# Will this change to a Trainium2 kernel pass its check?

The kernel runs 3 model parts in a row (vith, stable3, phimoe) on the 8 cores of one Trainium2 chip. It is written with Tile and Bass and kept as a source tree under src/, which a build step joins into one file. The check builds it, runs it in the instruction-level simulator with the race detector on, and compares the outputs with a reference. The source before the change passes.

## The change

~~~diff
--- a/src/common/attention.py
+++ b/src/common/attention.py
@@ -8,11 +8,10 @@
     heads: int
     scale: float
     causal: bool
-def prepare(k, qk, v, heads):
-    nc = k.nc
-    nc.gpsimd.memset(qk[64:128, :, :], 0.0)
-    nc.gpsimd.memset(qk[TOP : TOP + 1, heads:, :], 1.0)
-    nc.gpsimd.memset(v[:, :, :, E : E + 1], 1.0)
+def prepare(engine, qk, v, heads):
+    engine.memset(qk[64:128, :, :], 0.0)
+    engine.memset(qk[TOP : TOP + 1, heads:, :], 1.0)
+    engine.memset(v[:, :, :, E : E + 1], 1.0)
 def keys_of(c, tile):
     return (tile + 1) * 128 if c.causal else c.tokens
 def maxima(k, c, b, qk):
--- a/src/phimoe/plan.py
+++ b/src/phimoe/plan.py
@@ -2,7 +2,7 @@
 BUFS = [
     ("p.w_gate", c.CHUNKS * 2 * c.F * 2, "v.attn", "p.up", 1),
     ("p.w_up", c.CHUNKS * 2 * c.F * 2, "v.mlp0", "p.up", 1),
-    ("p.w_down", c.KD * c.D * 2, "s.two", "p.up", 1),
+    ("p.w_down", c.KD * c.D * 2, "p.up", "p.up", 1),
     ("p.cols16", 2 * c.CHUNKS * 2, "start", "v.qkv", 1),
     ("p.cols", 2 * c.CHUNKS * 4, "start", "p.up", 1),
     ("p.gates16", 4 * 2, "start", "p.up", 1),
--- a/src/phimoe/sparse.py
+++ b/src/phimoe/sparse.py
@@ -6,28 +6,33 @@
 TILES += [(1, q, slice(0, 128), slice(128 * q - 448, 128 * q - 320)) for q in range(4, 7)]
 def scaled(k, out, ps, m):
     gain, bias = k["p.cols"][:, 0, m : m + 1], k["p.cols"][:, 1, m : m + 1]
-    if m % 3 == 2:
+    if m % 9 in (1, 3, 5, 7):
         k.nc.scalar.activation(out, ps, ACT.Identity, bias=bias, scale=gain)
     else:
         k.nc.vector.tensor_scalar(out, ps, gain, bias, op0=ALU.mult, op1=ALU.add)
-def picked(k):
+def picked(k, out):
     h, take = k["p.h"][:].rearrange("p j (q m) -> p j m q", m=c.CHUNKS), k["p.take"]
-    out = k.sb("p.picked", [128, c.CHUNKS, N])
     for q in range(0, c.CHUNKS, 4):
-        ps = k.ps("mid", [128, 4, N])
+        ps = k.ps("wide", [128, 4, N])
         for m in range(q, q + 4):
             for j in range(2):
                 k.nc.tensor.matmul(ps[:, m - q, :], lhsT=h[:, j, m, :], rhs=take[:, j, :], start=j == 0, stop=j == 1)
         for m in range(q, q + 4):
             scaled(k, out[:, m, :], ps[:, m - q, :], m)
-    return out
-def hidden(k, x):
+        yield range(q, q + 4)
+def hidden(k):
     nc = k.nc
+    x = k.sb("p.picked", [128, c.CHUNKS, N])
     both = [k.ps("mid", [128, c.KD, c.SLOTS]) for _ in range(2)]
-    for ps, w in zip(both, (k["p.w_gate"], k["p.w_up"])):
-        for e, q, part, cols in TILES:
-            for m in range(c.CHUNKS):
-                nc.tensor.matmul(ps[part, q, :], lhsT=w[:, e, m, cols], rhs=x[:, m, e * c.SLOTS : (e + 1) * c.SLOTS], start=m == 0, stop=m == c.CHUNKS - 1)
+    ahead = picked(k, x)
+    chunks = next(ahead)
+    while chunks is not None:
+        more = next(ahead, None)
+        for m in chunks:
+            for ps, w in zip(both, (k["p.w_gate"], k["p.w_up"])):
+                for i, (e, q, part, cols) in enumerate(TILES):
+                    nc.tensor.matmul(ps[part, q, :], lhsT=w[:, e, m, cols], rhs=x[:, m, e * c.SLOTS : (e + 1) * c.SLOTS], start=m == 0 and i == 0, stop=m == c.CHUNKS - 1, skip_group_check=True)
+        chunks = more
     silu, hid = k.sb("p.silu", [128, c.KD, c.SLOTS], F32), k.sb("p.hidden", [128, c.KD, c.SLOTS])
     nc.scalar.activation(silu[:], both[0][:], ACT.Silu)
     nc.vector.tensor_tensor(hid[:], both[1][:], silu[:], op=ALU.mult)
@@ -54,5 +59,5 @@
             nc.tensor.matmul(ps[:].rearrange("p s f -> p (s f)"), lhsT=give[:, j, :], rhs=rows[:, q * 512 : (q + 1) * 512], start=True, stop=True)
             (nc.scalar.copy if q % 2 else nc.vector.tensor_copy)(part[:, 2 * q : 2 * q + 2, j, :], ps[:])
 def run(k):
-    spread(k, down(k, hidden(k, picked(k))))
+    spread(k, down(k, hidden(k)))
 
--- a/src/schedule.py
+++ b/src/schedule.py
@@ -1,3 +1,4 @@
+from src.common.ctx import ACT
 from src.common.order import chain, run, take, weave
 from src.common.vectors import Vectors
 from src.phimoe import dense as p_dense
@@ -54,7 +55,7 @@
         if t < 6:
             v_qkv.project(k, t)
         if t:
-            v_qkv.add_bias(k, t - 1)
+            v_qkv.collect(k, t - 1)
         if t < 4:
             v_ln.normed(k, t + 2)
             v_ln.turned(k, t + 2)
@@ -62,6 +63,8 @@
             v_qkv.turn(k, t - 1)
         if t < 3:
             v_ln.statistics(k, t + 3)
+        if t == 3:
+            k.nc.scalar.preload_act_table(ACT.Exp)
     s_load.angles(k)
     p_load.vectors(k)
 def vith_attention(k):
@@ -71,6 +74,7 @@
     run(take(top, 2))
     k.vectors.turn()
     run(top)
+    v_fold.up(k)
     bias = s_fold.bias(k)
     weave(v_attn.weights(k, 1), v_attn.maxima(k, 2))
     run(take(bias, 1), v_attn.mix(k, 1))
@@ -78,10 +82,9 @@
     run(take(bias, 2), v_attn.mix(k, 2))
     v_ln.residual(k)
     weave(v_attn.weights(k, 0), take(bias, 6))
-    run(v_attn.mix(k, 0), p_select.prepare(k))
+    run(v_attn.mix(k, 0))
     return bias
 def vith_out(k, bias):
-    v_fold.up(k)
     run(v_out.project(k, 1))
     second = v_out.project(k, 2)
     run(take(second, 1))
@@ -89,8 +92,9 @@
     last = v_out.project(k, 0)
     run(take(last, 1))
     weave(last, v_out.normed(k, 2), take(bias, 5))
-    weave(v_out.normed(k, 0), (bias, 2), v_fold.up_gains(k))
+    weave(v_out.normed(k, 0), (bias, 2), (v_fold.up_gains(k), 2), p_select.prepare(k))
 def vith_mlp(k):
+    k.nc.scalar.preload_act_table(ACT.Gelu_apprx_tanh)
     s_fold.begin(k)
     fold = s_fold.chunks(k)
     weave((chain(v_mlp.up(k, 1), v_mlp.down(k, 1)), 2), take(fold, 5))
@@ -110,9 +114,10 @@
 def stable3_projections(k, up):
     s_qkv.begin(k)
     weave(s_qkv.run(k, 0), take(up, 5))
+    k.nc.scalar.preload_act_table(ACT.Exp)
     second = s_qkv.run(k, 1)
-    weave(s_attn.maxima(k, 0), take(second, 2), take(up, 3))
-    weave(s_attn.weights(k, 0), take(second, 2))
+    weave(s_attn.maxima(k, 0), take(second, 5), take(up, 3))
+    weave(s_attn.weights(k, 0), take(second, 3))
     run(s_attn.mix(k, 0), up)
     weave(second, v_finish.rows(k, 1), v_finish.rows(k, 2))
     run(v_finish.total(k, 0))
@@ -121,16 +126,14 @@
     k.sb("s.y", [128, 4, 320])
     for b in range(2):
         s_load.residual(k, b)
-    down = k.stream.pieces(*p_load.down(k))
-    weave(s_attn.maxima(k, 1), take(down, 5))
-    weave(s_attn.weights(k, 1), take(down, 5))
-    run(s_attn.mix(k, 1))
-    weave(s_out.run(k, 0), down)
+    run(s_attn.maxima(k, 1), s_attn.weights(k, 1), s_attn.mix(k, 1))
+    run(s_out.run(k, 0))
     p_norm.send(k)
     run(v_finish.rows(k, 0), s_out.run(k, 1))
-    v_finish.store(k)
     p_norm.run(k)
     p_norm.residual(k)
+    k.stream.load(*p_load.down(k))
+    v_finish.store(k)
     s_out.store(k)
 def phimoe(k):
     k.sb("p.part", [128, 8, 2, 256])
--- a/src/stable3/qkv.py
+++ b/src/stable3/qkv.py
@@ -3,7 +3,7 @@
 from src.stable3 import config as c
 from src.stable3 import ln
 def begin(k):
-    attention.prepare(k, k.sb("s.qk", [128, 2 * c.HEADS, c.TOKENS]), k.sb("s.val", [128, 4, c.HEADS, attention.V]), c.HEADS)
+    attention.prepare(k.nc.gpsimd, k.sb("s.qk", [128, 2 * c.HEADS, c.TOKENS]), k.sb("s.val", [128, 4, c.HEADS, attention.V]), c.HEADS)
 def turn(k, t, src, bias, rows):
     nc = k.nc
     cs, n = k["s.cs"], c.ROT
@@ -30,7 +30,8 @@
         for i in range(2):
             for m in range(c.CHUNKS):
                 k.pe = nc.tensor.matmul(ps[:, i, 0:480], lhsT=h[:, m, j * 128 : (j + 1) * 128], rhs=w[:, m, i, :], start=m == 0, stop=m == c.CHUNKS - 1)
-            yield
+                if m % 4 == 3:
+                    yield
         rows = k.sb("s.rows", [128, 2, c.HEADS, c.E])
         src = slots(ps[:])
         turn(k, t, src[:, :, 0 : c.HEADS], bias[:, :, 0 : c.HEADS], rows)
--- a/src/vith/fold.py
+++ b/src/vith/fold.py
@@ -8,11 +8,11 @@
         k.nc.vector.tensor_scalar_mul(folded[:, :, m, :], w[:, :, m, :], gain[:, m : m + 1])
 def biases(k):
     nc, w = k.nc, k["v.w_qkv"]
-    ps = k.ps("mid", [128, 3, c.WIDTH])
-    nc.tensor.matmul(ps[:], lhsT=k.consts.ones, rhs=k["v.b_row"][:], start=True, stop=False)
+    ps = k.ps("mid", [1, 3, c.WIDTH])
+    nc.tensor.matmul(ps[:], lhsT=k.consts.ones[:, 0:1], rhs=k["v.b_row"][:], start=True, stop=False)
     for m in range(c.CHUNKS):
-        nc.tensor.matmul(ps[:], lhsT=k["v.ga16"][:, 1, m : m + 1].to_broadcast([128, 128]), rhs=w[:, :, m, :], start=False, stop=m == c.CHUNKS - 1)
-    nc.scalar.copy(k.sb("v.bias", [128, 3, c.WIDTH], F32)[:], ps[:])
+        nc.tensor.matmul(ps[:], lhsT=k["v.ga16"][:, 1, m : m + 1], rhs=w[:, :, m, :], start=False, stop=m == c.CHUNKS - 1)
+    nc.scalar.copy(k.sb("v.bias", [1, 3, c.WIDTH])[:], ps[:])
 def up(k):
     nc, w = k.nc, k["v.w_up"]
     ps = k.ps("small", [128, c.HT])
--- a/src/vith/plan.py
+++ b/src/vith/plan.py
@@ -7,7 +7,7 @@
     ("v.w_down", c.HT * c.D * 2, "start", "v.mlp0", 1),
     ("v.w_fold", 3 * CH * c.WIDTH * 2, "start", "v.qkv", 1),
     ("v.b_row", 3 * c.WIDTH * 2, "start", "v.qkv", 1),
-    ("v.bias", 3 * c.WIDTH * 4, "start", "v.qkv", 1),
+    ("v.bias", 3 * c.WIDTH * 2, "start", "v.qkv", 1),
     ("v.ga16", 2 * CH * 2, "start", "v.qkv", 1),
     ("v.gain", CH * 4, "start", "v.qkv", 1),
     ("v.bup", c.HT * 4, "start", "v.mlp0", 1),
--- a/src/vith/qkv.py
+++ b/src/vith/qkv.py
@@ -3,14 +3,15 @@
 from src.vith import config as c
 def begin(k):
     rows = k.sb("v.rows", [128, 6, 3, c.HEADS, attention.V])
-    attention.prepare(k, k.sb("v.qk", [128, 2 * c.HEADS, c.TOKENS]), rows[:, :, 2], c.HEADS)
+    attention.prepare(k.nc.vector, k.sb("v.qk", [128, 2 * c.HEADS, c.TOKENS]), rows[:, :, 2], c.HEADS)
 def project(k, t):
     nc, w = k.nc, k["v.w_fold"]
     ps = k.t[f"v.ps{t}"] = k.ps("mid", [128, 3, c.HEADS, c.E])
     for m in range(c.CHUNKS):
-        nc.tensor.matmul(ps[:], lhsT=k[f"v.h1{t}"][:, m, :], rhs=w[:, :, m, :], start=m == 0, stop=m == c.CHUNKS - 1)
-def add_bias(k, t):
-    k.nc.vector.tensor_tensor(k["v.rows"][:, t, :, :, 0 : c.E], k[f"v.ps{t}"][:], k["v.bias"][:].rearrange("p s (h e) -> p s h e", e=c.E), op=ALU.add)
+        nc.tensor.matmul(ps[:], lhsT=k[f"v.h1{t}"][:, m, :], rhs=w[:, :, m, :], start=m == 0, stop=False)
+    nc.tensor.matmul(ps[:], lhsT=k.consts.ones, rhs=k["v.bias"][:], start=False, stop=True)
+def collect(k, t):
+    k.nc.scalar.copy(k["v.rows"][:, t, :, :, 0 : c.E], k[f"v.ps{t}"][:])
 def turn(k, t):
     tr = k.ps("mid", [128, 2, c.HEADS, 128], BF)
     for s in range(2):
~~~

## Review

The change alters PSUM accumulation in src/phimoe/sparse.py, the placement of p.w_down, and several engine orders. Which files does the source tree hold?

~~~text
$ wc -l src/*
    1 src/NAME
  206 src/build.py
   55 src/common/arena.py
   74 src/common/attention.py
   24 src/common/consts.py
   31 src/common/ctx.py
   32 src/common/exchange.py
   50 src/common/norm.py
   20 src/common/order.py
   16 src/common/stream.py
   24 src/common/vectors.py
   28 src/main.py
    8 src/phimoe/config.py
   44 src/phimoe/dense.py
   18 src/phimoe/finish.py
   25 src/phimoe/load.py
   37 src/phimoe/norm_in.py
   41 src/phimoe/plan.py
   37 src/phimoe/select.py
   57 src/phimoe/sparse.py
  150 src/schedule.py
   21 src/stable3/attn.py
   11 src/stable3/config.py
   29 src/stable3/fold.py
   16 src/stable3/ln.py
   25 src/stable3/load.py
   26 src/stable3/out.py
   35 src/stable3/plan.py
   45 src/stable3/qkv.py
   11 src/vith/attn.py
   10 src/vith/config.py
   34 src/vith/finish.py
   26 src/vith/fold.py
   21 src/vith/ln_in.py
   29 src/vith/load.py
   27 src/vith/mlp.py
   31 src/vith/out.py
   49 src/vith/plan.py
   19 src/vith/qkv.py
 1443 total
~~~

The listing shows 1443 lines. How does src/phimoe/sparse.py write the PSUM tiles that the changed loops now interleave?

~~~text
$ cat -n src/phimoe/sparse.py | sed -n '1,57p'
1	from src.common.ctx import ACT, ALU, F32
2	from src.phimoe import config as c
3	from src.phimoe.select import N
4	TILES = [(0, q, slice(0, 128), slice(128 * q, 128 * q + 128)) for q in range(3)]
5	TILES += [(0, 3, slice(0, 64), slice(384, 448)), (1, 3, slice(64, 128), slice(0, 64))]
6	TILES += [(1, q, slice(0, 128), slice(128 * q - 448, 128 * q - 320)) for q in range(4, 7)]
7	def scaled(k, out, ps, m):
8	    gain, bias = k["p.cols"][:, 0, m : m + 1], k["p.cols"][:, 1, m : m + 1]
9	    if m % 3 == 2:
10	        k.nc.scalar.activation(out, ps, ACT.Identity, bias=bias, scale=gain)
11	    else:
12	        k.nc.vector.tensor_scalar(out, ps, gain, bias, op0=ALU.mult, op1=ALU.add)
13	def picked(k):
14	    h, take = k["p.h"][:].rearrange("p j (q m) -> p j m q", m=c.CHUNKS), k["p.take"]
15	    out = k.sb("p.picked", [128, c.CHUNKS, N])
16	    for q in range(0, c.CHUNKS, 4):
17	        ps = k.ps("mid", [128, 4, N])
18	        for m in range(q, q + 4):
19	            for j in range(2):
20	                k.nc.tensor.matmul(ps[:, m - q, :], lhsT=h[:, j, m, :], rhs=take[:, j, :], start=j == 0, stop=j == 1)
21	        for m in range(q, q + 4):
22	            scaled(k, out[:, m, :], ps[:, m - q, :], m)
23	    return out
24	def hidden(k, x):
25	    nc = k.nc
26	    both = [k.ps("mid", [128, c.KD, c.SLOTS]) for _ in range(2)]
27	    for ps, w in zip(both, (k["p.w_gate"], k["p.w_up"])):
28	        for e, q, part, cols in TILES:
29	            for m in range(c.CHUNKS):
30	                nc.tensor.matmul(ps[part, q, :], lhsT=w[:, e, m, cols], rhs=x[:, m, e * c.SLOTS : (e + 1) * c.SLOTS], start=m == 0, stop=m == c.CHUNKS - 1)
31	    silu, hid = k.sb("p.silu", [128, c.KD, c.SLOTS], F32), k.sb("p.hidden", [128, c.KD, c.SLOTS])
32	    nc.scalar.activation(silu[:], both[0][:], ACT.Silu)
33	    nc.vector.tensor_tensor(hid[:], both[1][:], silu[:], op=ALU.mult)
34	    return hid
35	def down(k, hid):
36	    nc, w = k.nc, k["p.w_down"]
37	    out = k.sb("p.rows", [128, c.D])
38	    for q in range(0, c.D, 1024):
39	        ps = k.ps("wide", [128, 2, 512])
40	        for i in range(2):
41	            cols = slice(q + 512 * i, q + 512 * i + 512)
42	            for s in range(4):
43	                for e in range(2):
44	                    _, block, part, _ = TILES[4 * e + s]
45	                    nc.tensor.matmul(ps[64 * e : 64 * e + 64, i, :], lhsT=hid[part, block, :], rhs=w[part, block, cols], start=s == 0, stop=s == 3)
46	            (nc.scalar.copy if i else nc.vector.tensor_copy)(out[:, cols], ps[:, i, :])
47	    return out
48	def spread(k, rows):
49	    nc = k.nc
50	    part, give = k["p.part"], k["p.give"]
51	    for j in range(2):
52	        for q in range(4):
53	            ps = k.ps("mid", [128, 2, c.OWN])
54	            nc.tensor.matmul(ps[:].rearrange("p s f -> p (s f)"), lhsT=give[:, j, :], rhs=rows[:, q * 512 : (q + 1) * 512], start=True, stop=True)
55	            (nc.scalar.copy if q % 2 else nc.vector.tensor_copy)(part[:, 2 * q : 2 * q + 2, j, :], ps[:])
56	def run(k):
57	    spread(k, down(k, hidden(k, picked(k))))
~~~

src/phimoe/sparse.py writes seven blocks into each of the two mid tiles of hidden, now with a start flag on the first block alone. What follows in lines 81 to 150 of src/schedule.py, where the p.w_down load moves and preload_act_table calls are added?

~~~text
$ cat -n src/schedule.py | sed -n '81,150p'
81	    run(v_attn.mix(k, 0), p_select.prepare(k))
82	    return bias
83	def vith_out(k, bias):
84	    v_fold.up(k)
85	    run(v_out.project(k, 1))
86	    second = v_out.project(k, 2)
87	    run(take(second, 1))
88	    weave(second, v_out.normed(k, 1))
89	    last = v_out.project(k, 0)
90	    run(take(last, 1))
91	    weave(last, v_out.normed(k, 2), take(bias, 5))
92	    weave(v_out.normed(k, 0), (bias, 2), v_fold.up_gains(k))
93	def vith_mlp(k):
94	    s_fold.begin(k)
95	    fold = s_fold.chunks(k)
96	    weave((chain(v_mlp.up(k, 1), v_mlp.down(k, 1)), 2), take(fold, 5))
97	    p_select.count(k)
98	    weave((v_mlp.up(k, 2), 2), take(fold, 2))
99	    down = v_mlp.down(k, 2)
100	    weave(take(down, 2), take(fold, 1))
101	    run(v_finish.total(k, 1))
102	    weave(down, s_ln.own(k, 0), take(fold, 2))
103	    up = k.stream.pieces(*p_load.inner(k, "up"))
104	    weave(v_mlp.up(k, 0), take(up, 3))
105	    down = v_mlp.down(k, 0)
106	    weave(take(down, 3), take(up, 2))
107	    run(v_finish.total(k, 2))
108	    weave(down, s_ln.own(k, 1), take(up, 1))
109	    return up
110	def stable3_projections(k, up):
111	    s_qkv.begin(k)
112	    weave(s_qkv.run(k, 0), take(up, 5))
113	    second = s_qkv.run(k, 1)
114	    weave(s_attn.maxima(k, 0), take(second, 2), take(up, 3))
115	    weave(s_attn.weights(k, 0), take(second, 2))
116	    run(s_attn.mix(k, 0), up)
117	    weave(second, v_finish.rows(k, 1), v_finish.rows(k, 2))
118	    run(v_finish.total(k, 0))
119	def stable3_output(k):
120	    k.sb("s.res", [128, 4, 320])
121	    k.sb("s.y", [128, 4, 320])
122	    for b in range(2):
123	        s_load.residual(k, b)
124	    down = k.stream.pieces(*p_load.down(k))
125	    weave(s_attn.maxima(k, 1), take(down, 5))
126	    weave(s_attn.weights(k, 1), take(down, 5))
127	    run(s_attn.mix(k, 1))
128	    weave(s_out.run(k, 0), down)
129	    p_norm.send(k)
130	    run(v_finish.rows(k, 0), s_out.run(k, 1))
131	    v_finish.store(k)
132	    p_norm.run(k)
133	    p_norm.residual(k)
134	    s_out.store(k)
135	def phimoe(k):
136	    k.sb("p.part", [128, 8, 2, 256])
137	    with k.tc.If(p_select.crowded(k)) as crowded:
138	        p_dense.run(k)
139	    with crowded.Else():
140	        p_sparse.run(k)
141	    p_finish.send(k)
142	    p_finish.total(k)
143	def run_all(k):
144	    buffers(k)
145	    vith_front(k)
146	    vith_out(k, vith_attention(k))
147	    up = vith_mlp(k)
148	    stable3_projections(k, up)
149	    stable3_output(k)
150	    phimoe(k)
~~~

The pools behind k.sb and k.ps may be opened in the top file. What does src/main.py open and in what order?

~~~text
$ cat -n src/main.py | sed -n '1,28p'
1	from src import schedule
2	from src.common.arena import Arena
3	from src.common import consts, vectors
4	from src.common.ctx import BF, Ctx
5	from src.common.exchange import Exchange
6	from src.common.stream import Stream
7	from src.phimoe import plan as p_plan
8	from src.stable3 import plan as s_plan
9	from src.vith import plan as v_plan
10	ALL = ("core_a", "core_b", "hbm")
11	BANKS = {"wide": (0, 2, 2), "mid": (4, 3, 1), "small": (7, 1, 1)}
12	BUFS = consts.BUFS + vectors.BUFS + v_plan.BUFS + s_plan.BUFS + p_plan.BUFS
13	def input_shard_spec():
14	    col, row = (None, ALL), (ALL, None)
15	    return {
16	        "vith_w_q": col, "vith_w_k": col, "vith_w_v": col, "vith_w_up": col, "vith_w_down": row,
17	        "vith_b_q": (ALL,), "vith_b_k": (ALL,), "vith_b_v": (ALL,), "vith_b_up": (ALL,),
18	        "stable3_w_q": col, "stable3_w_k": col, "stable3_w_v": col, "stable3_w_o": col,
19	        "phimoe_w_gate": (ALL, None, None), "phimoe_w_up": (ALL, None, None), "phimoe_w_down": (ALL, None, None),
20	        "phimoe_gates": col,
21	    }
22	def tile_stack_vith_stable3_phimoe_kernel(tc, ins, outs):
23	    k = Ctx(tc, ins, outs)
24	    k.t["dtype"] = BF
25	    with Arena(tc, schedule.STAGES, BUFS, BANKS) as k.arena:
26	        k.consts, k.exchange, k.stream = consts.Consts(k), Exchange(k), Stream(k)
27	        with tc.manual_schedule():
28	            schedule.run_all(k)
~~~

src/main.py gives wide banks 0 to 3 in two buffers, mid banks 4 to 6, small bank 7. The change weaves p_select.prepare with generators and gives weights. How do take, weave, run and chain in src/common/order.py treat generators and plain results?

~~~text
$ cat -n src/common/order.py | sed -n '1,20p'
1	def run(*stages):
2	    for stage in stages:
3	        for _ in stage:
4	            pass
5	def weave(*stages):
6	    live = [s if isinstance(s, tuple) else (s, 1) for s in stages]
7	    while live:
8	        for stage in list(live):
9	            for _ in range(stage[1]):
10	                if next(stage[0], live) is live:
11	                    live.remove(stage)
12	                    break
13	def chain(*stages):
14	    for stage in stages:
15	        yield from stage
16	def take(stage, steps):
17	    for _ in range(steps):
18	        if next(stage, take) is take:
19	            return
20	        yield
~~~

p_select.prepare moves from a run in vith_attention to a weave in vith_out. Is prepare in src/phimoe/select.py a generator, and what does it use of PSUM and engines?

~~~text
$ cat -n src/phimoe/select.py | sed -n '1,37p'
1	from src.common.ctx import ALU, AX, BF, F32, I32
2	from src.phimoe import config as c
3	N = c.EXPERTS * c.SLOTS
4	def prepare(k):
5	    nc = k.nc
6	    gates, flat = k["p.gates"], k["p.gates"][:].rearrange("p j x -> p (j x)")
7	    mask, mask16 = k.sb("p.mask", [128, 2, c.EXPERTS], F32), k.sb("p.mask16", [128, 2, c.EXPERTS])
8	    nc.vector.tensor_scalar(mask[:].rearrange("p j x -> p (j x)"), flat, 0.0, None, op0=ALU.not_equal)
9	    nc.vector.tensor_copy(mask16[:], mask[:])
10	    ps = k.ps("small", [128, 3, c.EXPERTS])
11	    for j in range(2):
12	        nc.tensor.matmul(ps[:, j, :], lhsT=k.consts.upper[:], rhs=mask16[:, j, :], start=True, stop=j == 0)
13	        if j:
14	            nc.tensor.matmul(ps[:, j, :], lhsT=k.consts.ones_sq[:], rhs=mask16[:, 0, :], start=False, stop=True)
15	    for j in range(2):
16	        nc.tensor.matmul(ps[:, 2, :], lhsT=k.consts.ones_sq[:], rhs=mask16[:, j, :], start=j == 0, stop=j == 1)
17	    yield
18	    pos = k.sb("p.pos", [128, 3, c.EXPERTS], F32)
19	    nc.vector.tensor_copy(pos[:], ps[:])
20	    most = k.sb("p.most", [1, 1], F32)
21	    nc.vector.tensor_reduce(most[:], pos[0:1, 2, :], axis=AX.X, op=ALU.max)
22	    nc.vector.tensor_copy(k.sb("p.count", [1, 1], I32)[:], most[:])
23	    take, give = k.sb("p.take", [128, 2, N]), k.sb("p.give16", [128, 2, N])
24	    for j in range(2):
25	        for x in range(c.EXPERTS):
26	            at = slice(x * c.SLOTS, (x + 1) * c.SLOTS)
27	            for out, scale in ((take, mask), (give, gates)):
28	                nc.vector.tensor_scalar(out[:, j, at], k.consts.count[:, 0 : c.SLOTS], pos[:, j, x : x + 1], scale[:, j, x : x + 1], op0=ALU.is_equal, op1=ALU.mult)
29	    yield
30	    tr = k.ps("mid", [128, 2, 128], BF)
31	    for j in range(2):
32	        nc.tensor.transpose(tr[:, j, :], give[:, j, :], k.consts.eye[:])
33	    nc.vector.tensor_copy(k.sb("p.give", [128, 2, 128])[:], tr[:])
34	def count(k):
35	    k.t["p.tokens"] = k.nc.values_load(k["p.count"][0:1, 0:1], min_val=0, max_val=c.TOKENS)
36	def crowded(k):
37	    return k["p.tokens"] > c.SLOTS
~~~

p_select.prepare allocates the one small bank, yields while its matmul result is unread, then reads it at line 19. The start flag on block 0 alone in hidden depends on what start does to a PSUM bank. Which lines of docs/ describe start, accumulation groups, or the group check?

~~~text
$ grep -rnE 'skip_group_check|start=|start flag|accumulation group|zero region|has_written|pending.zero' docs
(library or docs, not printed)
~~~

Does the bias generator of src/stable3/fold.py, woven beside p_select.prepare by the change, use the small bank too? Which lines of src/ allocate each of wide, mid and small, or call attention.prepare?

~~~text
$ grep -rnE '\.ps\(|prepare\(|norm\.|wide|small' src
src/main.py:11:BANKS = {"wide": (0, 2, 2), "mid": (4, 3, 1), "small": (7, 1, 1)}
src/stable3/attn.py:12:    tr = k.ps("mid", [128, 5, 128], k["dtype"])
src/stable3/fold.py:21:    ps = k.ps("wide", [128, 2, 512])
src/stable3/ln.py:5:    yield from norm.columns(k, "s.ln", n[:], k[f"v.y{b + 1}"][:], c.EPS, c.HALF)
src/stable3/qkv.py:6:    attention.prepare(k, k.sb("s.qk", [128, 2 * c.HEADS, c.TOKENS]), k.sb("s.val", [128, 4, c.HEADS, attention.V]), c.HEADS)
src/stable3/qkv.py:10:    wide = lambda v: v.unsqueeze(1).unsqueeze(1).to_broadcast([128, 2, c.HEADS, v.shape[-1]])
src/stable3/qkv.py:15:    nc.vector.tensor_tensor(a[:, 0], x, wide(cs[:, 0, t].rearrange("p a n -> p (a n)")), op=ALU.mult)
src/stable3/qkv.py:16:    nc.vector.tensor_tensor(a[:, 1, :, :, 0:n], x[:, :, :, n:], wide(cs[:, 1, t, 0]), op=ALU.mult)
src/stable3/qkv.py:17:    nc.vector.tensor_tensor(a[:, 1, :, :, n:], x[:, :, :, 0:n], wide(cs[:, 1, t, 1]), op=ALU.mult)
src/stable3/qkv.py:29:        ps = k.ps("wide", [128, 2, 512])
src/stable3/qkv.py:40:        tr = k.ps("mid", [128, 2, c.HEADS, 128], k["dtype"])
src/stable3/out.py:13:        ps = k.ps("mid", [128, c.OWN])
src/schedule.py:81:    run(v_attn.mix(k, 0), p_select.prepare(k))
src/schedule.py:129:    p_norm.send(k)
src/schedule.py:132:    p_norm.run(k)
src/schedule.py:133:    p_norm.residual(k)
src/common/norm.py:37:    ps = k.ps("small", [128, 2, n])
src/common/norm.py:48:    wide = lambda v: v.unsqueeze(1).to_broadcast([128, m, n])
src/common/norm.py:49:    nc.vector.tensor_tensor(sq[:], x, wide(mean[:, 0, :]), op=ALU.subtract)
src/common/norm.py:50:    nc.vector.tensor_tensor(out, sq[:], wide(rstd[:]), op=ALU.mult)
src/common/ctx.py:31:        return self.arena.ps(tag, shape, dtype)
src/common/consts.py:24:        g.iota(self.count[:], pattern=[[1, 128]], base=1, channel_multiplier=0, allow_small_or_imprecise_dtypes=True)
src/common/vectors.py:16:        ps = k.ps("small", [128, N], BF)
src/common/attention.py:11:def prepare(k, qk, v, heads):
src/common/attention.py:25:            s = k.ps("wide", [128, n])
src/common/attention.py:36:        row = k.ps("small", [128, 2, 2, 128])
src/common/attention.py:48:            s = k.ps("mid", [128, 2, 256])
src/common/attention.py:65:        av = k.ps("small", [128, 2, 2, 128])
src/vith/mlp.py:9:        ps = k.ps("mid", [128, 8, 32])
src/vith/mlp.py:19:        ps = k.ps("mid", [128, 2, 256])
src/vith/ln_in.py:5:    ps = k.ps("wide", [128, c.CHUNKS, 96], BF)
src/vith/ln_in.py:11:    k.t[f"v.ln{t}"] = norm.row_statistics(k, "v.ln", k[f"v.xt{t}"][:], c.EPS, 4)
src/vith/ln_in.py:14:    norm.rows(k, xn[:], k[f"v.xt{t}"][:], *k[f"v.ln{t}"])
src/vith/ln_in.py:16:    ps = k.ps("wide", [128, c.CHUNKS, 128], BF)
src/vith/fold.py:11:    ps = k.ps("mid", [128, 3, c.WIDTH])
src/vith/fold.py:18:    ps = k.ps("small", [128, c.HT])
src/vith/finish.py:7:    ps = k.ps("mid", [128, c.CHUNKS, 32])
src/vith/finish.py:16:    tr = k.ps("wide", [32, c.CHUNKS, 128], BF)
src/vith/qkv.py:6:    attention.prepare(k, k.sb("v.qk", [128, 2 * c.HEADS, c.TOKENS]), rows[:, :, 2], c.HEADS)
src/vith/qkv.py:9:    ps = k.t[f"v.ps{t}"] = k.ps("mid", [128, 3, c.HEADS, c.E])
(57 lines in all)
~~~

Does docs/trainium-docs/memories/02-psum.md list as working blocks 1 to 6 with start false after block 0 cleared the bank?

~~~text
$ cat -n docs/trainium-docs/memories/02-psum.md | sed -n '124,175p'
(library or docs, not printed)
~~~

The bias generator uses wide and not small, and docs/trainium-docs/memories/02-psum.md lists as working a start flag on just the first matmul in a bank and quadrant, if the groups there use disjoint columns and the group check is skipped. src/common/norm.py line 37 does take small, which prepare holds across its yield. Where does norm.columns yield around the allocation and the read of its small tile?

~~~text
$ cat -n src/common/norm.py | sed -n '20,50p'
20	    mv, std = k.sb(f"{tag}.mv", [n, 2], F32), k.sb(f"{tag}.std", [n, 1], F32)
21	    nc.vector.bn_aggr(mv[:], st[:])
22	    nc.vector.tensor_scalar_add(std[:], mv[:, 1:2], eps)
23	    nc.scalar.activation(std[:], std[:], ACT.Sqrt)
24	    return mv, std
25	def rows(k, out, x, mv, std):
26	    k.nc.vector.reciprocal(std[:], std[:])
27	    k.nc.vector.tensor_scalar(out, x, mv[:, 0:1], std[:], op0=ALU.subtract, op1=ALU.mult)
28	def columns(k, tag, out, x, eps, width):
29	    nc = k.nc
30	    _, m, n = x.shape
31	    both = k.sb(f"{tag}.both", [128, 2, n], F32)
32	    sq = k.sb(f"{tag}.sq", [128, m, n], F32)
33	    nc.scalar.activation(sq[:], x, ACT.Square)
34	    nc.vector.tensor_reduce(both[:, 0, :], x.rearrange("p m n -> p n m"), axis=AX.X, op=ALU.add)
35	    nc.vector.tensor_reduce(both[:, 1, :], sq[:].rearrange("p m n -> p n m"), axis=AX.X, op=ALU.add)
36	    yield
37	    ps = k.ps("small", [128, 2, n])
38	    nc.tensor.matmul(ps[:], lhsT=k.consts.ones32[:], rhs=both[:], start=True, stop=True)
39	    mean, var = k.sb(f"{tag}.mean", [128, 2, n], F32), k.sb(f"{tag}.var", [128, n], F32)
40	    nc.vector.tensor_scalar_mul(mean[:], ps[:], 1.0 / width)
41	    nc.vector.tensor_tensor(var[:], mean[:, 0, :], mean[:, 0, :], op=ALU.mult)
42	    nc.vector.tensor_tensor(var[:], mean[:, 1, :], var[:], op=ALU.subtract)
43	    nc.vector.tensor_scalar(var[:], var[:], 0.0, eps, op0=ALU.max, op1=ALU.add)
44	    yield
45	    rstd = k.sb(f"{tag}.rstd", [128, n], F32)
46	    inverse_root(k, tag, rstd[:], var[:])
47	    yield
48	    wide = lambda v: v.unsqueeze(1).to_broadcast([128, m, n])
49	    nc.vector.tensor_tensor(sq[:], x, wide(mean[:, 0, :]), op=ALU.subtract)
50	    nc.vector.tensor_tensor(out, sq[:], wide(rstd[:]), op=ALU.mult)
~~~

At which step does v_out.normed in src/vith/out.py reach that small tile when it is woven with p_select.prepare?

~~~text
$ cat -n src/vith/out.py | sed -n '1,31p'
1	from src.common import norm
2	from src.common.ctx import ALU, BF, F32
3	from src.vith import config as c
4	def project(k, b):
5	    nc = k.nc
6	    k.exchange.wait(f"v.mixr{b}", nc.tensor)
7	    got = k[f"v.mixr{b}"][:].rearrange("t r f -> t (r f)")
8	    tr = k.ps("mid", [128, c.CHUNKS, 32], BF)
9	    for m in range(c.CHUNKS):
10	        nc.tensor.transpose(tr[:, m, :], got[:, m * 128 : (m + 1) * 128], k.consts.eye[0:32, 0:32])
11	    mixt = k.sb("v.mixt", [128, c.CHUNKS, 32])
12	    nc.vector.tensor_copy(mixt[:], tr[:])
13	    yield
14	    w = k["v.w_o"]
15	    y = k.ps("mid", [128, c.CHUNKS, 32])
16	    for m in range(c.CHUNKS):
17	        for i in range(c.CHUNKS):
18	            nc.tensor.matmul(y[:, m, :], lhsT=w[:, i, m * 128 : (m + 1) * 128], rhs=mixt[:, i, :], start=i == 0, stop=i == c.CHUNKS - 1)
19	        if m % 2:
20	            yield
21	    k.t[f"v.x2{b}"] = x2 = k.sb("v.x2", [128, c.CHUNKS, 32], F32)
22	    nc.vector.tensor_tensor(x2[:], y[:], k["v.xb"][:, :, 32 * b : 32 * b + 32], op=ALU.add)
23	def normed(k, b):
24	    x2 = k[f"v.x2{b}"]
25	    own = k.sb("v.h2own", [128, c.CHUNKS, 32])
26	    yield from norm.columns(k, "v.lm", own[:], x2[:], c.EPS, c.D)
27	    h2 = k.sb(f"v.h2{b}", [128, 8, c.CHUNKS, 32])
28	    k.exchange.gather(f"v.h2{b}", h2[:].rearrange("p r m t -> p r (m t)"), own[:].rearrange("p m t -> p (m t)"), "R p f -> S p R f")
29	    x2b = k.sb(f"v.x2b{b}", [128, c.CHUNKS, 32], F32)
30	    k.nc.vector.tensor_tensor(x2b[:], x2[:], k.vectors.full("vith_b_down").unsqueeze(2).to_broadcast([128, c.CHUNKS, 32]), op=ALU.add)
31	    yield
~~~

v_out.normed takes small in its second step. In round one of the weave prepare takes small and yields before its read at select.py line 19, so round two allocates small again first. How do the Tile pages say a slot is released and a cycle reported?

~~~text
$ grep -rnE '[Dd]eadlock|release[sd]? (when|after|by|at)|manual_schedule|use.after.release|stale' docs/trainium-docs/programming-models/02-tile.md
(library or docs, not printed)
~~~

The Tile page, line 206, asks of a manual schedule an order that can run; its case of a deadlock at the compile is a slot whose release depends solely on work written later on the engine of the instruction that wants it. Here the matmul that needs the small bank and the copy that frees it are on two engines, tied by the vector multiply between them. Does the check stop there?

## Verdict

1. The change moves p_select.prepare from run (schedule.py line 81) into the last weave of vith_out, beside v_out.normed(k, 0). main.py line 11 gives small one buffer, bank 7.
2. Before, run exhausted prepare without another stage between its steps, so its vector copy (select.py line 19) read the bank before a later small tile was allocated.
3. By order.py lines 5 to 12, round one runs normed to norm.py line 36, then prepare to select.py line 17: small is written, not yet read.
4. Round two resumes normed first. norm.py line 37 allocates small again; its matmul at line 38 needs the bank free. The vector multiply at line 40 waits for that matmul. The copy that frees the bank, select.py line 19, is written later on the same vector engine. main.py line 27 fixes the written order, so matmul, multiply and copy wait in a ring. This is the risk that weighs most, and it fires at build.
5. Closed: in hidden, the first start clears the bank on all quadrants, and the first matmul of each later block overwrites; the blocks in one quadrant use disjoint columns and the group check is skipped (02-psum.md lines 156 to 166). bias uses wide, not small (stable3/fold.py line 21).
6. Open, weighed as less likely: the new place of p.w_down, loaded before v_finish.store and s_out.store; the bf16 rounding of v.bias; preload_act_table; the vector memsets.

Forecast: deadlock.

## The check

~~~text
tile_stack_vith_stable3_phimoe.py: 37 modules, 1284 lines
E   concourse.bass_interp.DeadlockException: Deadlock detected!
E   Tile small_1330 (needed by I-1331, InstMatmult from src/common/norm.py:38) is waiting for a slot of tag 'small' (without tag= or offset=, a tile's tag is its name) of pool 'banks' (bufs=1); all of that tag's slots are held by small_1324.
E   If the tiles on a line above must be live at the same time, raise bufs= for their tag or give some of them another tag.
E   If tiles on the same bytes must be live at the same time, give one of them other bytes, for example with offset= or a larger ring window.
Core 0 deadlocked waiting for tile slot small_1330 (space=PSUM, bytes=262144, tag=Some("small_banks_98")) in I-1331
(cores stuck: [0]; every core's waits and its program are in check.log)
1 failed
~~~

## Finding the cause

The check stopped at the build with a deadlock over the one slot of tag small. Does the build get past this point once prepare reads its small tile before it yields?

The message names small_1330, needed by the matmul at src/common/norm.py line 38, while small_1324 holds the one slot (src/main.py line 11). The changed last weave of vith_out in src/schedule.py added p_select.prepare. In round one prepare writes its small tile (src/phimoe/select.py lines 10 to 16) and yields at line 17. In round two v_out.normed(k, 0) runs first and allocates small at norm.py line 37; its vector multiply at line 40 waits for the matmul at line 38. The vector copy at select.py line 19, which frees the held tile, is written after that multiply, and the manual schedule keeps this order. Before the change, run exhausted prepare alone, so its yield with an unread tile did no harm.

~~~diff
--- a/src/phimoe/select.py
+++ b/src/phimoe/select.py
@@ -14,9 +14,9 @@
             nc.tensor.matmul(ps[:, j, :], lhsT=k.consts.ones_sq[:], rhs=mask16[:, 0, :], start=False, stop=True)
     for j in range(2):
         nc.tensor.matmul(ps[:, 2, :], lhsT=k.consts.ones_sq[:], rhs=mask16[:, j, :], start=j == 0, stop=j == 1)
-    yield
     pos = k.sb("p.pos", [128, 3, c.EXPERTS], F32)
     nc.vector.tensor_copy(pos[:], ps[:])
+    yield
     most = k.sb("p.most", [1, 1], F32)
     nc.vector.tensor_reduce(most[:], pos[0:1, 2, :], axis=AX.X, op=ALU.max)
     nc.vector.tensor_copy(k.sb("p.count", [1, 1], I32)[:], most[:])
~~~

The small slot is freed before normed asks for it, so this deadlock should go away and the build likely completes. The check likely passes; the points left open, above all the new place and load order of p.w_down, are where another failure would most likely show.

~~~text
tile_stack_vith_stable3_phimoe.py: 37 modules, 1284 lines
Relative error of output 0 in the simulator: 3.503e-03
Relative error of output 1 in the simulator: 4.906e-03
Relative error of output 2 in the simulator: 5.947e-03
1 passed
~~~

The fix was run again with one part left out at a time (lines of the changed kernel):
- src/phimoe/select.py:17: needed; without it: E   concourse.bass_interp.DeadlockException: Deadlock detected!
- src/phimoe/select.py:20: not needed, the check passes without it.

What is left of the fix, which passes:

~~~diff
--- a/src/phimoe/select.py
+++ b/src/phimoe/select.py
@@ -14,7 +14,6 @@
             nc.tensor.matmul(ps[:, j, :], lhsT=k.consts.ones_sq[:], rhs=mask16[:, 0, :], start=False, stop=True)
     for j in range(2):
         nc.tensor.matmul(ps[:, 2, :], lhsT=k.consts.ones_sq[:], rhs=mask16[:, j, :], start=j == 0, stop=j == 1)
-    yield
     pos = k.sb("p.pos", [128, 3, c.EXPERTS], F32)
     nc.vector.tensor_copy(pos[:], ps[:])
     most = k.sb("p.most", [1, 1], F32)
~~~

## Why

The build stops with a deadlock over PSUM tag small, which src/main.py gives one buffer. In the changed last weave of vith_out, p_select.prepare writes its small tile and yields before the vector copy into p.pos (src/phimoe/select.py line 19). v_out.normed(k, 0) resumes first: its matmul at src/common/norm.py line 38 needs the slot, and its vector multiply at line 40, written ahead of that copy, needs the matmul. The message shows small_1330 waiting for the slot of small_1324. Removing only that yield passes. The runs do not isolate the vector order from the rest of the ring.

In these runs, a yield between writing and copying the small tile held where run exhausted prepare alone and failed where prepare was woven with normed; woven without that yield, it held.

Read before the verdict: src/phimoe/sparse.py:1-57, src/schedule.py:81-150, src/main.py:1-28, src/common/order.py:1-20, src/phimoe/select.py:1-37, docs/trainium-docs/memories/02-psum.md:124-175, src/common/norm.py:20-50, src/vith/out.py:1-31.
